# Will this change to a Trainium2 kernel pass its check?

The kernel runs 4 model parts in a row (eva02, gmlpl, whispd, pythia410) on the 8 cores of one Trainium2 chip. It is written with Tile and Bass and kept as a source tree under src/, which a build step joins into one file. The check builds it, runs it in the instruction-level simulator with the race detector on, and compares the outputs with a reference. The source before the change passes.

## The change

~~~diff
--- a/src/common/constants.py
+++ b/src/common/constants.py
@@ -15,21 +15,16 @@
         nc.vector.tensor_copy(self.ident[:], self.ident32[:])
         nc.vector.memset(self.ones[:], 1.0)
         nc.vector.memset(self.power[:], -0.5)
-        self.picks, self.own = {}, {}
-        for a, width, at in ((16, 80, 32), (12, 12, 0), (6, 6, 0)):
+        self.picks = {}
+        for a, width, at in ((16, 80, 32), (12, 12, 0)):
             wide = zone.take(f"pick{a}", [8 * a, width], BF16)
             self.picks[a] = (wide, at)
             if width > a:
                 nc.vector.memset(wide[:], 0.0)
             with nc.allow_low_precision("0 and 1 only"):
                 nc.vector.tensor_reduce(out=wide[:, at:at + a], in_=self.ident[:8 * a, :8 * a].rearrange("p (r j) -> p j r", r=8), axis=AX.X, op=Alu.add)
-        for a in (12, 6):
-            self.own[a] = zone.take(f"own{a}", [8 * a, a], BF16)
         self.half = zone.take("half", [96, 48], BF16)
     def select(self, env):
         nc = env.nc
-        me = env.rank_on(nc.gpsimd)
-        for a, tile in self.own.items():
-            nc.gpsimd.tensor_copy(tile[:], self.ident[:8 * a, bass.ds(me * a, a)])
-        nc.gpsimd.tensor_copy(self.half[:], self.ident[:96, bass.ds(me // 4 * 48, 48)])
+        nc.gpsimd.tensor_copy(self.half[:], self.ident[:96, bass.ds(env.rank_on(nc.gpsimd) // 4 * 48, 48)])
 
--- a/src/pythia410/config.py
+++ b/src/pythia410/config.py
@@ -2,7 +2,6 @@
 D = 1024
 KT = D // 128
 B = 48
-OWN = 6
 HD = 64
 COLS = 128
 PAST = 128
--- a/src/pythia410/output.py
+++ b/src/pythia410/output.py
@@ -1,6 +1,5 @@
 from concourse.mybir import AluOpType as Alu
 from concourse.mybir import ActivationFunctionType as Act
-from src.common.own import sum_rows
 from src.common.section import wait
 from src.pythia410 import config as c
 def up(env, s, p, bank, ready, free=None):
@@ -37,13 +36,21 @@
     s.keep([a, b], p.part, env.arena.pairs[pair])
 def finish(env, s, p, k, pair):
     nc = env.nc
-    ps = env.arena.pair(pair, 512, c.OWN)
-    residual = [(k.ones[:, :c.OWN], p.brow[1]), (k.own[c.OWN][:], p.x)]
-    ticks = sum_rows(env, s, k, ps, p.land, c.OWN, 1, c.OWN, bias=p.brow[0][:], residual=residual)
+    ps, eye = env.arena.pair(pair, 512, c.B), k.ident[:c.B, :c.B]
+    ticks = []
+    for h in range(2):
+        cols = slice(h * 512, (h + 1) * 512)
+        for i in range(2):
+            nc.tensor.matmul(ps[:, h, :], lhsT=k.ones[:, :c.B], rhs=p.brow[i][:, cols], start=i == 0, stop=False)
+        nc.tensor.matmul(ps[:, h, :], lhsT=eye, rhs=p.x[:, cols], start=False, stop=False)
+    for h in range(2):
+        for r in range(8):
+            mm = nc.tensor.matmul(ps[:, h, :], lhsT=eye, rhs=p.parts[:, r, h * 512:(h + 1) * 512], start=False, stop=r == 7)
+        ticks.append(s.pe(mm))
     wait(nc.vector, ticks[0])
-    a = s.dve(nc.vector.tensor_copy(p.yown[:, 0:512], ps[:, 0, :]))
+    a = s.dve(nc.vector.tensor_copy(p.y[:, 0:512], ps[:, 0, :]))
     wait(nc.scalar, ticks[1])
-    b = s.act(nc.scalar.copy(p.yown[:, 512:1024], ps[:, 1, :]))
-    s.keep(ticks[1], p.land, p.x, *p.brow, k.picks[c.OWN][0], k.own[c.OWN], k.ones)
-    s.keep([a, b], p.yown, env.arena.pairs[pair])
+    b = s.act(nc.scalar.copy(p.y[:, 512:1024], ps[:, 1, :]))
+    s.keep(ticks[1], p.parts, p.x, *p.brow, k.ident, k.ones)
+    s.keep([a, b], p.y, env.arena.pairs[pair])
 
--- a/src/pythia410/plan.py
+++ b/src/pythia410/plan.py
@@ -29,6 +29,9 @@
         vec = [(n, s("pythia410_" + n), 128) for n in ("g_a", "b_a", "g_m", "b_m", "b_up")]
         self.cols = Columns(env, zone, "p", 6, vec)
         assert zone.at <= env.whisp_kept
+        zone.rewind(env.whisp_kept)
+        self.parts = t("p_parts", [c.B, 8, c.D])
+        assert zone.at <= env.whisp_outputs
         zone.rewind(env.whisp_outputs)
         self.wup = t("p_wup", [128, c.KT, c.FF])
         self.wdown = t("p_wdown", [128, c.FK, c.D])
@@ -37,11 +40,10 @@
         zone.rewind(env.main_free)
         t = zone.take
         self.part = t("p_part", [c.B, c.D])
-        self.land = t("p_land", [c.B, 1, c.D])
+        self.xn = t("p_xn", [c.B, c.D])
         assert zone.at <= env.whisp_y[0]
         zone.rewind(env.whisp_y[1])
         self.x = t("p_x", [c.B, c.D])
-        self.xn = t("p_xn", [c.B, c.D])
         self.ln = NormBuffers(zone, "p_ln", c.B, c.D, k.power)
         self.rt = t("p_rt", [c.B, 4, 4, c.ROT], F32)
         self.qkv = t("p_qkv", [c.B, 3, c.COLS])
@@ -53,6 +55,5 @@
         self.pn = t("p_pn", [1, 2 * c.B])
         self.new = t("p_new", [128, c.B], F32)
         self.mixt = t("p_mixt", [128, c.B])
-        self.yown = t("p_yown", [c.OWN, c.D])
         self.y = t("p_y", [c.B, c.D])
 
--- a/src/pythia410/project.py
+++ b/src/pythia410/project.py
@@ -4,21 +4,14 @@
 from src.common.section import wait
 from src.common.warm import warm
 from src.pythia410 import config as c
-def enter(env, s, p, k, y, pair, free=None):
+def enter(env, s, p, k, y):
     nc = env.nc
-    ps = env.arena.pair(pair, 512, c.B)
-    pick = k.ident[:96, 48:96]
-    wait(nc.tensor, free)
-    t0 = s.pe(nc.tensor.matmul(ps[:, 0, :], lhsT=pick, rhs=y[:, 0:512], start=True, stop=True))
-    nc.tensor.matmul(ps[:, 1, 0:256], lhsT=pick, rhs=y[:, 512:768], start=True, stop=True)
-    t1 = s.pe(nc.tensor.matmul(ps[:, 1, 256:512], lhsT=pick, rhs=y[:, 0:256], start=True, stop=True))
-    t = row_stats(env, s, p.ln, [(ps[:, h, :], tick) for h, tick in enumerate((t0, t1))], c.EPS)
-    for h in range(2):
-        wait(nc.scalar, p.ln.read[h])
-        copied = s.act(nc.scalar.copy(p.x[:, h * 512:(h + 1) * 512], ps[:, h, :]))
-    done = row_apply(env, s, p.ln, p.xn[:], p.x[:], [t, copied])
-    s.keep(t1, y)
-    s.keep(copied, env.arena.pairs[pair])
+    nc.gpsimd.tensor_copy(p.x[:, 768:1024], y[:, 0:256])
+    again = s.pool(nc.gpsimd.tensor_copy(p.x[:, 512:768], y[:, 512:768]))
+    t = s.dve(nc.vector.tensor_copy(p.x[:, 0:512], y[:, 0:512]))
+    t = row_stats(env, s, p.ln, [(p.x[:, 0:512], t), (p.x[:, 512:1024], again)], c.EPS)
+    done = row_apply(env, s, p.ln, p.xn[:], p.x[:], t)
+    s.keep([s.now("dve"), again], y)
     s.keep(done, p.x)
     return done
 def activations(env, s, p, k, banks, ready, free=None):
--- a/src/pythia410/steps.py
+++ b/src/pythia410/steps.py
@@ -6,7 +6,7 @@
 def tokens(env, k, p, y, idle=0, pieces=1):
     with Section(env, "pythia_in") as s:
         env.fill.idle(s, idle, pieces)
-        u = project.enter(env, s, p, k, y, 0)
+        u = project.enter(env, s, p, k, y)
         warm(env, s, k, 8)
         prime(env, s, k, Act.Gelu_apprx_tanh)
         ha, hm = project.activations(env, s, p, k, (4, 6), u)
--- a/src/schedule.py
+++ b/src/schedule.py
@@ -100,54 +100,52 @@
         m.scatter(eb.part[:], a=16)
     with meet(env, "a", w.pays[:], env.y1[0:2]) as m:
         whisp.cross_attend(env, k, w)
-        m.scatter(w.pay[:], "R (S a) n -> S a R n", a=wc.OWN)
+        m.gather(w.pay[:], STATS)
         gmlp.finish(env, k, g, "a", ea.out, 1)
         m.gather(ga.out[:], TO_DRAM, a=16)
     gmlp.store(env, ga)
     pload.keys(env, q, stream, pcache.CHUNKS, after=w.fm)
-    with meet(env, "a", w.xn[:]) as m:
-        whisp.join(env, k, w)
-        m.gather(w.xn2[:], whisp.TO_ALL)
     with meet(env, "b", gb.rows[:], env.y0[2:5]) as m:
         eva.finish(env, k, e, "b", 1)
         gmlp.norm_rows(env, g, "b", eb.out)
         m.gather(gb.xn[:], SPREAD, a=16)
         m.gather(eb.out[:], TO_DRAM, a=16)
+    pload.values(env, q, stream)
+    pload.rows(env, q, stream)
+    with meet(env, "a", w.parts[:]) as m:
+        whisp.join(env, k, w)
+        m.gather(w.pd[:], STATS)
+    whisp.other_half(env, w)
     pcache.clear(env, q)
-    pload.values(env, q, stream, after=w.cmixt)
-    pload.rows(env, q, stream)
     pload.ffn_weights(env, q, stream)
     pcache.pieces(env, q, k, env.fill, pcache.CHUNKS)
-    with meet(env, "a", w.land[:, 0, :]) as m:
-        whisp.feed_forward(env, k, w)
-        m.scatter(w.pd[:], whisp.TO_OWNERS, a=wc.OWN)
     eva.store(env, eb)
     with meet(env, "b", gb.st_all[:]) as m:
         gmlp.project_in(env, k, g, "b")
         m.gather(gb.st_rows[:], STATS)
-    with meet(env, "a", w.y[:]) as m:
-        whisp.finish(env, k, w)
-        m.gather(w.y2own[:], whisp.TO_ALL)
-    gmlp.project_main(env, k, g, "b")
+    whisp.finish(env, k, w, 1)
     pcache.tables(env, q)
     eva.columns(env, k, q.cols)
     eva.pieces(env, len(env.fill.left))
+    with meet(env, "a", w.parts[:]) as m:
+        m.gather(w.pd0[:], STATS)
+    gmlp.project_main(env, k, g, "b")
     with meet(env, "b", gb.land[:]) as m:
         gmlp.mix(env, k, g, "b")
         gmlp.partials(env, k, g, "b")
         m.scatter(gb.part[:], a=16)
-    with meet(env, "a", q.land[:, 0, :]) as m:
-        pythia.tokens(env, k, q, w.y)
-        m.scatter(q.part[:], whisp.TO_OWNERS, a=pc.OWN)
+    whisp.finish(env, k, w, 0)
+    whisp.store(env, w, 1)
+    whisp.store(env, w, 0)
+    with meet(env, "a", q.parts[:]) as m:
+        pythia.tokens(env, k, q, w.y[1])
+        m.gather(q.part[:], STATS)
     with meet(env, "b", env.y1[2:4]) as m:
         gmlp.finish(env, k, g, "b", eb.out, 1)
         m.gather(gb.out[:], TO_DRAM, a=16)
-    whisp.store(env, w)
-    with meet(env, "a", q.y[:]) as m:
-        pythia.finish(env, k, q)
-        m.gather(q.yown[:], whisp.TO_ALL)
+    pythia.finish(env, k, q)
+    pythia.store(env, q)
     gmlp.store(env, gb)
-    pythia.store(env, q)
 def run(tc, ins, outs):
     env = Env(tc, ins, outs, ZONES)
     nc = env.nc
--- a/src/whispd/cross_attention.py
+++ b/src/whispd/cross_attention.py
@@ -48,7 +48,7 @@
     neg, tot = stats[:, :, :, 0:3], stats[:, :, :, 3:6]
     view = lambda i, n: p.fm[:, i, :n * 12].rearrange("p (i j s) -> p i j s", i=n, j=4)
     low, w, den = view(0, 1), view(1, 2), view(2, 1)
-    both = [c.OWN, 2, 4, 3]
+    both = [c.T, 2, 4, 3]
     def dve(inst):
         t = s.dve(inst)
         wait(nc.vector, t)
@@ -62,7 +62,7 @@
     dve(nc.vector.reciprocal(p.fm[:, 3, :12], p.fm[:, 2, :12]))
     dve(nc.vector.tensor_tensor(out=w, in0=w, in1=view(3, 1).to_broadcast(both), op=Alu.mult))
     for i in range(2):
-        share = p.fm[:, 1, i * 12:(i + 1) * 12].rearrange("p (j h) -> p j h", j=4).unsqueeze(3).to_broadcast([c.OWN, 4, 3, 64])
+        share = p.fm[:, 1, i * 12:(i + 1) * 12].rearrange("p (j h) -> p j h", j=4).unsqueeze(3).to_broadcast([c.T, 4, 3, 64])
         heads = p.pays[:, 4 * i:4 * i + 4, :c.COLS // 2].bitcast(BF16).rearrange("p j (h e) -> p j h e", h=3)
         t = s.dve(nc.vector.tensor_tensor(out=p.cmix[:, i, :].rearrange("p (j h e) -> p j h e", j=4, h=3), in0=heads, in1=share, op=Alu.mult))
     wait(nc.vector, t)
@@ -71,13 +71,13 @@
     return done
 def turn_mix(env, s, p, k, bank, ready, free=None):
     nc = env.nc
-    ps = env.arena.bank16(bank, c.KT * c.OWN).rearrange("p (k t) -> p k t", k=c.KT)
+    ps = env.arena.bank16(bank, c.KT * c.T).rearrange("p (k t) -> p k t", k=c.KT)
     wait(nc.tensor, ready, free)
     for kt in range(c.KT):
-        tr = nc.tensor.transpose(ps[:, kt, :], p.cmix[:, 0, kt * 128:(kt + 1) * 128], k.ident[:c.OWN, :c.OWN])
+        tr = nc.tensor.transpose(ps[:, kt, :], p.cmix[:, 0, kt * 128:(kt + 1) * 128], k.ident[:c.T, :c.T])
     t = s.pe(tr)
     wait(nc.vector, t)
-    u = s.dve(nc.vector.tensor_copy(p.cmixt[:], ps))
+    u = s.dve(nc.vector.tensor_copy(p.mixt[:], ps))
     s.keep(t, p.cmix, k.ident)
     s.keep(u, *env.arena.homes([bank]))
     return u
--- a/src/whispd/ffn.py
+++ b/src/whispd/ffn.py
@@ -15,21 +15,42 @@
     s.keep(t, p.ht, p.wup)
     s.keep(out[-1], p.cols.cols)
     return out
-def down_partial(env, s, p, pair, ready, free=None):
+def down_partial(env, s, p, pair, half, out, ready, free=None):
     nc = env.nc
-    ps = env.arena.pair(pair, 384, c.T)
+    ps = env.arena.pair(pair, 384, c.HALF)
     wait(nc.tensor, free)
     ticks = []
     for h in range(2):
         for m in range(c.FK):
             wait(nc.tensor, ready[m] if h == 0 else None)
-            mm = nc.tensor.matmul(ps[:, h, :], lhsT=p.hid[:, m, :], rhs=p.wdown[:, m, h * 384:(h + 1) * 384], start=m == 0, stop=m == c.FK - 1)
+            mm = nc.tensor.matmul(ps[:, h, :], lhsT=p.hid[:, m, half * c.HALF:(half + 1) * c.HALF], rhs=p.wdown[:, m, h * 384:(h + 1) * 384], start=m == 0, stop=m == c.FK - 1)
         ticks.append(s.pe(mm))
     wait(nc.vector, ticks[0])
-    a = s.dve(nc.vector.tensor_copy(p.pd[:, 0:384], ps[:, 0, :]))
+    a = s.dve(nc.vector.tensor_copy(out[:, 0:384], ps[:, 0, :]))
     wait(nc.scalar, ticks[1])
-    b = s.act(nc.scalar.copy(p.pd[:, 384:768], ps[:, 1, :]))
+    b = s.act(nc.scalar.copy(out[:, 384:768], ps[:, 1, :]))
     s.keep(ticks[-1], p.hid, p.wdown)
-    s.keep([a, b], p.pd, env.arena.pairs[pair])
+    s.keep([a, b], out, env.arena.pairs[pair])
+    return [a, b]
+def finish(env, s, p, k, pair, half, free=None):
+    nc, pick = env.nc, k.ident[:c.T, half * c.HALF:(half + 1) * c.HALF]
+    ps = env.arena.pair(pair, 384, c.HALF)
+    wait(nc.tensor, free)
+    ticks = []
+    for h in range(2):
+        cols = slice(h * 384, (h + 1) * 384)
+        nc.tensor.matmul(ps[:, h, :], lhsT=k.ones[:, :c.HALF], rhs=p.brow[2][:, cols], start=True, stop=False)
+        for part in (p.oh, p.ol):
+            nc.tensor.matmul(ps[:, h, :], lhsT=pick, rhs=part[:, cols], start=False, stop=False)
+    for h in range(2):
+        for r in range(8):
+            mm = nc.tensor.matmul(ps[:, h, :], lhsT=k.ident[:c.HALF, :c.HALF], rhs=p.parts[:, r, h * 384:(h + 1) * 384], start=False, stop=r == 7)
+        ticks.append(s.pe(mm))
+    wait(nc.vector, ticks[0])
+    a = s.dve(nc.vector.tensor_copy(p.y[half][:, 0:384], ps[:, 0, :]))
+    wait(nc.scalar, ticks[1])
+    b = s.act(nc.scalar.copy(p.y[half][:, 384:768], ps[:, 1, :]))
+    s.keep(ticks[-1], p.oh, p.ol, p.brow[2], p.parts, k.ident, k.ones)
+    s.keep([a, b], p.y[half], env.arena.pairs[pair])
     return [a, b]
 
--- a/src/whispd/plan.py
+++ b/src/whispd/plan.py
@@ -12,18 +12,21 @@
         self.wcq = t("w_wcq", [128, c.KT, c.COLS])
         self.wup = t("w_wup", [128, c.KT, c.FF])
         self.wdown = t("w_wdown", [128, c.FK, c.D])
+        self.brow = [None, None, t("w_brow2", [1, c.D])]
+        env.whisp_parts = a["side"].at
         self.ckt = [t(f"w_ckt{g}", [n, c.SRC]) for g, (_, n) in enumerate(c.GROUPS)]
         self.cv = t("w_cv", [128, c.ST, c.COLS])
         self.bv = t("w_bv", [1, 2, c.COLS])
-        self.brow = [t(f"w_brow{i}", [1, c.D]) for i in range(3)]
+        self.brow[:2] = [t(f"w_brow{i}", [1, c.D]) for i in range(2)]
         self.mask = t("w_mask", [c.T, c.T])
-        self.pay = t("w_pay", [c.T, c.PAY], F32)
-        at = a["side"].at
-        self.pd = t("w_pd", [c.T, c.D])
-        self.y2own = t("w_y2own", [c.OWN, c.D])
-        a["side"].rewind(at)
         self.hi = t("w_hi", [c.T, c.D])
         self.lo = t("w_lo", [c.T, c.D])
+        at = a["side"].at
+        a["side"].rewind(env.whisp_parts)
+        self.parts = t("w_parts", [c.HALF, 8, c.D])
+        assert a["side"].at <= at
+        a["side"].rewind(at)
+        self.pay = t("w_pay", [c.T, c.PAY], F32)
         at = env.whisp_outputs = a["side"].at
         self.mem = t("w_mem", [128, c.ST, c.D])
         self.memt = t("w_memt", [128, c.KT, c.SRC])
@@ -46,18 +49,20 @@
         at = zone.at
         self.mix = t("w_mix", [c.HALF, c.COLS])
         zone.rewind(at)
-        self.pays = t("w_pays", [c.OWN, 8, c.PAY], F32)
+        self.pays = t("w_pays", [c.T, 8, c.PAY], F32)
+        zone.rewind(at)
+        self.pd0 = t("w_pd0", [c.HALF, c.D])
         zone.rewind(at)
         self.x0 = t("w_x0", [c.OWN, c.D])
         self.y1 = t("w_y1", [c.OWN, c.D])
-        self.xn2 = t("w_xn2", [c.OWN, c.D])
-        at = zone.at
-        self.y = t("w_y", [c.T, c.D])
-        env.whisp_y = at, zone.at
-        zone.rewind(at)
+        self.pd = t("w_pd", [c.HALF, c.D])
+        start = zone.at
+        self.y = [t(f"w_yh{i}", [c.HALF, c.D]) for i in range(2)]
+        env.whisp_y = start, zone.at
+        zone.rewind(start)
         self.xb = t("w_xb", [c.T, c.D])
         self.xn = t("w_xn", [c.T, c.D])
-        self.ln = [NormBuffers(zone, f"w_ln{i}", n, c.D, k.power) for i, n in enumerate((c.T, c.T, c.OWN))]
+        self.ln = [NormBuffers(zone, f"w_ln{i}", n, c.D, k.power) for i, n in enumerate((c.T, c.T, c.T))]
         self.ht = t("w_ht", [128, c.KT, c.T])
         self.q = [t(f"w_q{g}", [n, c.T]) for g, (_, n) in enumerate(c.GROUPS)]
         self.kt = [t(f"w_kt{g}", [n, c.T]) for g, (_, n) in enumerate(c.GROUPS)]
@@ -67,10 +72,9 @@
         self.p = t("w_p", [c.HALF, c.HEADS, c.T])
         self.pt = t("w_pt", [c.T, c.HEADS, c.HALF])
         self.mixt = t("w_mixt", [128, c.KT, c.T])
-        self.cmixt = t("w_cmixt", [128, c.KT, c.OWN])
-        self.oh = t("w_oh", [c.OWN, c.D])
-        self.ol = t("w_ol", [c.OWN, c.D])
-        self.fm = t("w_fm", [c.OWN, 4, 24], F32)
+        self.oh = t("w_oh", [c.T, c.D])
+        self.ol = t("w_ol", [c.T, c.D])
+        self.fm = t("w_fm", [c.T, 4, 24], F32)
         zone = env.arena["wave_a"]
         t, start = zone.take, env.block_diagonal
         zone.rewind(start)
@@ -78,7 +82,7 @@
         zone.rewind(start)
         self.cp = [t(f"w_cp{h}", [c.T, c.SRC]) for h in range(2)]
         zone.rewind(start)
-        self.cmix = t("w_cmix", [c.OWN, 2, c.D])
+        self.cmix = t("w_cmix", [c.T, 2, c.D])
         self.cpt = [t(f"w_cpt{h}", [128, c.ST, c.T]) for h in range(2)]
         zone.rewind(start)
 
--- a/src/whispd/steps.py
+++ b/src/whispd/steps.py
@@ -1,8 +1,7 @@
 from concourse.mybir import ActivationFunctionType as Act
 from src.common.norm import row_norm
-from src.common.own import sum_rows
-from src.common.section import Section, wait
-from src.common.warm import prime, warm
+from src.common.section import Section
+from src.common.warm import prime
 from src.whispd import config as c
 from src.whispd import cross_attention, enter, ffn, self_attention
 from src.whispd.block import back, heads_t, norm_sum, turn
@@ -45,39 +44,25 @@
         env.fill.idle(s, idle, pieces)
         prime(env, s, k, Act.Exp)
         t = cross_attention.join(env, s, p)
+        u = cross_attention.turn_mix(env, s, p, k, 4, t)
+        ps, eye = a.pair(0, 384, c.T), k.ident[:c.T, :c.T]
+        ticks = back(env, s, k, ps, c.T, p.mixt, p.wco, p.brow[1], [(eye, p.hi), (eye, p.lo)], u)
+        s.keep(ticks[-1], p.mixt, p.wco, p.brow[1], p.hi, p.lo, k.ident, k.ones)
+        t, low = norm_sum(env, s, p.ln[2], ps, ticks, p.oh, p.ol, p.xn)
         env.fill.idle(s, 6)
-        u = cross_attention.turn_mix(env, s, p, k, 4, t)
-        ps = a.pair(0, 384, c.OWN)
-        mine = k.own[c.OWN][:]
-        ticks = back(env, s, k, ps, c.OWN, p.cmixt, p.wco, p.brow[1], [(mine, p.hi), (mine, p.lo)], u)
-        s.keep(ticks[-1], p.cmixt, p.wco, p.brow[1], p.hi, p.lo, k.own[c.OWN], k.ones)
-        t, low = norm_sum(env, s, p.ln[2], ps, ticks, p.oh, p.ol, p.xn2)
-        env.fill.idle(s, 6)
-        s.keep(t, p.xn2)
         s.keep(low, a.pairs[0])
-def feed_forward(env, k, p, idle=0, pieces=1):
-    with Section(env, "whisp_ffn") as s:
-        env.fill.idle(s, idle, pieces)
-        ready = turn(env, s, p, k, p.xn, p.ht, (4, 6), "g_m", "b_m", None)
+        ready = turn(env, s, p, k, p.xn, p.ht, (4, 6), "g_m", "b_m", t)
         s.keep(s.now("pe"), p.xn)
         prime(env, s, k, Act.Gelu_apprx_tanh)
-        hid = ffn.up(env, s, p, (0, 1, 2), ready)
-        warm(env, s, k, 2)
-        ffn.down_partial(env, s, p, 2, hid, ready)
-        s.keep(hid, env.arena.pairs[0], env.arena.pairs[1])
-def finish(env, k, p, idle=0, pieces=1):
-    nc, a = env.nc, env.arena
+        hid = ffn.up(env, s, p, (2, 3, 0), [ready, low])
+        ffn.down_partial(env, s, p, 2, 1, p.pd, hid, ready)
+        s.keep(hid, a.pairs[0], a.pairs[1], p.hid)
+def other_half(env, p):
+    with Section(env, "whisp_half") as s:
+        ffn.down_partial(env, s, p, 2, 0, p.pd0, [None] * c.FK)
+def finish(env, k, p, half):
     with Section(env, "whisp_out") as s:
-        env.fill.idle(s, idle, pieces)
-        ps = a.pair(0, 384, c.OWN)
-        eye = k.ident[:c.OWN, :c.OWN]
-        ticks = sum_rows(env, s, k, ps, p.land, c.OWN, 1, c.OWN, bias=p.brow[2][:], residual=[(eye, p.oh), (eye, p.ol)])
-        s.keep(ticks[-1], p.land, p.oh, p.ol, p.brow[2], k.picks[c.OWN][0], k.ident, k.ones)
-        wait(nc.vector, ticks[0])
-        x = s.dve(nc.vector.tensor_copy(p.y2own[:, 0:384], ps[:, 0, :]))
-        wait(nc.scalar, ticks[1])
-        y = s.act(nc.scalar.copy(p.y2own[:, 384:768], ps[:, 1, :]))
-        s.keep([x, y], p.y2own, a.pairs[0])
-def store(env, p):
-    env.nc.sync.dma_start(out=env.outs[2][:, :], in_=p.y[:])
+        ffn.finish(env, s, p, k, 1, half)
+def store(env, p, half):
+    env.nc.sync.dma_start(out=env.outs[2][half * c.HALF:(half + 1) * c.HALF, :], in_=p.y[half][:])
 
~~~

## Review

The change rewrites where whisp and pythia tiles lie and swaps scatter exchanges for gathers. This read of src/whispd/plan.py is to show the order of the side, zone and wave_a tiles before the change: which offsets do the rewinds start from, and which tiles overlap?

~~~text
$ cat -n src/whispd/plan.py | sed -n '1,80p'
1	from src.common.arena import BF16, F32
2	from src.common.columns import Columns
3	from src.common.norm import NormBuffers
4	from src.whispd import config as c
5	class Plan:
6	    def __init__(self, env, k):
7	        a, s = env.arena, env.src
8	        t = a["side"].take
9	        self.wckv = t("w_wckv", [128, c.KT, 2, c.COLS])
10	        self.wqkv = t("w_wqkv", [128, c.KT, 3, c.COLS])
11	        env.whisp_kept = a["side"].at
12	        self.wcq = t("w_wcq", [128, c.KT, c.COLS])
13	        self.wup = t("w_wup", [128, c.KT, c.FF])
14	        self.wdown = t("w_wdown", [128, c.FK, c.D])
15	        self.ckt = [t(f"w_ckt{g}", [n, c.SRC]) for g, (_, n) in enumerate(c.GROUPS)]
16	        self.cv = t("w_cv", [128, c.ST, c.COLS])
17	        self.bv = t("w_bv", [1, 2, c.COLS])
18	        self.brow = [t(f"w_brow{i}", [1, c.D]) for i in range(3)]
19	        self.mask = t("w_mask", [c.T, c.T])
20	        self.pay = t("w_pay", [c.T, c.PAY], F32)
21	        at = a["side"].at
22	        self.pd = t("w_pd", [c.T, c.D])
23	        self.y2own = t("w_y2own", [c.OWN, c.D])
24	        a["side"].rewind(at)
25	        self.hi = t("w_hi", [c.T, c.D])
26	        self.lo = t("w_lo", [c.T, c.D])
27	        at = env.whisp_outputs = a["side"].at
28	        self.mem = t("w_mem", [128, c.ST, c.D])
29	        self.memt = t("w_memt", [128, c.KT, c.SRC])
30	        end = a["side"].at
31	        a["side"].rewind(at)
32	        self.wo = t("w_wo", [128, c.KT, c.D])
33	        self.wco = t("w_wco", [128, c.KT, c.D])
34	        assert a["side"].at == end
35	        self.hid = t("w_hid", [128, c.FK, c.T])
36	        self.land = t("w_land", [c.T, 1, c.D])
37	        vec = [(n, s("whispd_" + n), 128) for n in ("g_a", "b_a", "g_c", "b_c", "g_m", "b_m", "b_up")]
38	        for n in ("b_q", "b_k", "b_cq", "b_ck"):
39	            vec += [(f"{n}{g}", env.ins["whispd_" + n][x:x + m], m) for g, (x, m) in enumerate(c.GROUPS)]
40	        self.cols = Columns(env, a["side"], "w", 6, vec)
41	        self.tokens(env, k)
42	    def tokens(self, env, k):
43	        zone = env.arena["main"]
44	        zone.rewind(env.main_free)
45	        t = zone.take
46	        at = zone.at
47	        self.mix = t("w_mix", [c.HALF, c.COLS])
48	        zone.rewind(at)
49	        self.pays = t("w_pays", [c.OWN, 8, c.PAY], F32)
50	        zone.rewind(at)
51	        self.x0 = t("w_x0", [c.OWN, c.D])
52	        self.y1 = t("w_y1", [c.OWN, c.D])
53	        self.xn2 = t("w_xn2", [c.OWN, c.D])
54	        at = zone.at
55	        self.y = t("w_y", [c.T, c.D])
56	        env.whisp_y = at, zone.at
57	        zone.rewind(at)
58	        self.xb = t("w_xb", [c.T, c.D])
59	        self.xn = t("w_xn", [c.T, c.D])
60	        self.ln = [NormBuffers(zone, f"w_ln{i}", n, c.D, k.power) for i, n in enumerate((c.T, c.T, c.OWN))]
61	        self.ht = t("w_ht", [128, c.KT, c.T])
62	        self.q = [t(f"w_q{g}", [n, c.T]) for g, (_, n) in enumerate(c.GROUPS)]
63	        self.kt = [t(f"w_kt{g}", [n, c.T]) for g, (_, n) in enumerate(c.GROUPS)]
64	        self.v = t("w_v", [c.T, c.COLS])
65	        self.neg = t("w_neg", [c.T, c.HEADS], F32)
66	        self.sum = t("w_sum", [c.T, c.HEADS], F32)
67	        self.p = t("w_p", [c.HALF, c.HEADS, c.T])
68	        self.pt = t("w_pt", [c.T, c.HEADS, c.HALF])
69	        self.mixt = t("w_mixt", [128, c.KT, c.T])
70	        self.cmixt = t("w_cmixt", [128, c.KT, c.OWN])
71	        self.oh = t("w_oh", [c.OWN, c.D])
72	        self.ol = t("w_ol", [c.OWN, c.D])
73	        self.fm = t("w_fm", [c.OWN, 4, 24], F32)
74	        zone = env.arena["wave_a"]
75	        t, start = zone.take, env.block_diagonal
76	        zone.rewind(start)
77	        self.mg = t("w_mg", [c.HALF, 8, c.COLS])
78	        zone.rewind(start)
79	        self.cp = [t(f"w_cp{h}", [c.T, c.SRC]) for h in range(2)]
80	        zone.rewind(start)
~~~

Plan.py puts w_pd and w_hi at one offset after w_pay. This read of src/schedule.py is to show the unchanged order of meets, loads and streams.

~~~text
$ cat -n src/schedule.py | sed -n '1,80p'
1	from concourse import mybir
2	from concourse.mybir import dt
3	from src.common.constants import Constants
4	from src.common.env import Env
5	from src.common.exchange import SPREAD, STATS, meet
6	from src.common.stream import Stream
7	from src.common.warm import Fill
8	from src.eva02 import config as ec
9	from src.eva02 import load as eload
10	from src.eva02 import steps as eva
11	from src.eva02.attention import Pipeline
12	from src.eva02.plan import Plan as EvaPlan
13	from src.gmlpl import config as gc
14	from src.gmlpl import load as gload
15	from src.gmlpl import steps as gmlp
16	from src.gmlpl.plan import Plan as GmlpPlan
17	from src.pythia410 import cache as pcache
18	from src.pythia410 import config as pc
19	from src.pythia410 import load as pload
20	from src.pythia410 import steps as pythia
21	from src.pythia410.plan import Plan as PythiaPlan
22	from src.whispd import config as wc
23	from src.whispd import enter as wenter
24	from src.whispd import load as wload
25	from src.whispd import steps as whisp
26	from src.whispd.source import Source
27	from src.whispd.plan import Plan as WhispPlan
28	ZONES = (("const", 1792), ("front", 43520), ("main", 22528), ("wave_a", 33920), ("wave_b", 44288), ("side", 58496), ("link", 8192))
29	ORDERED = {mybir.EngineType.PE, mybir.EngineType.Activation, mybir.EngineType.DVE, mybir.EngineType.Pool}
30	TO_DRAM = "R (b a) d -> S b (R a) d"
31	def program(env, k, stream, e, g, w, q):
32	    ea, eb, ga, gb = e.w["a"], e.w["b"], g.w["a"], g.w["b"]
33	    pa, pb = Pipeline(env, e, k, "a", 2), Pipeline(env, e, k, "b", 2)
34	    e.cols2.clear(env)
35	    w.cols.clear(env)
36	    eload.first(env, e, stream)
37	    wload.mask(env, w)
38	    eload.second(env, e, stream)
39	    wload.source(env, w, stream)
40	    eva.project(env, k, e)
41	    eload.third(env, e, stream)
42	    eva.columns(env, k, e.cols2, w.cols)
43	    Source(env, w, k, env.fill)
44	    with meet(env, "a", ea.land[:]) as m:
45	        eva.attend(env, pa)
46	        m.scatter(ea.part[:], a=16)
47	    k.select(env)
48	    with meet(env, "a", ea.rows[:]) as m:
49	        eva.attend(env, pb, 3)
50	        eva.own_rows(env, k, e, "a", pb, 4)
51	        m.gather(ea.xn[:], SPREAD, a=16)
52	    with meet(env, "b", eb.land[:]) as m:
53	        eva.attend(env, pb)
54	        m.scatter(eb.part[:], a=16)
55	    with meet(env, "a", ea.st_all[:]) as m:
56	        eva.gate(env, k, e, "a")
57	        m.gather(ea.st_rows[:], STATS)
58	    gload.weights(env, g, stream, after=ea.ht)
59	    with meet(env, "b", eb.rows[:]) as m:
60	        eva.own_rows(env, k, e, "b", 2, 4)
61	        m.gather(eb.xn[:], SPREAD, a=16)
62	    with meet(env, "a", ea.land[:]) as m:
63	        eva.down(env, k, e, "a")
64	        m.scatter(ea.part[:], a=16)
65	    wload.attention_weights(env, w, stream, after=ea.mv)
66	    eva.gate(env, k, e, "b", [0])
67	    with meet(env, "a", ga.rows[:], env.y0[0:2]) as m:
68	        eva.finish(env, k, e, "a", 2)
69	        gmlp.norm_rows(env, g, "a", ea.out, 6)
70	        m.gather(ga.xn[:], SPREAD, a=16)
71	        m.gather(ea.out[:], TO_DRAM, a=16)
72	    eva.gate(env, k, e, "b", [1])
73	    gmlp.ahead(env, k, g)
74	    with meet(env, "a", ga.st_all[:]) as m:
75	        gmlp.project_in(env, k, g, "a", 4)
76	        m.gather(ga.st_rows[:], STATS)
77	    wload.ffn_weights(env, w, stream, after=ga.ht)
78	    wenter.residual_rows(env, w)
79	    eva.store(env, ea)
80	    gmlp.project_main(env, k, g, "a")
~~~

Schedule.py line 5 takes meet from src/common/exchange.py. This read asks how meet, gather and scatter move rows and which landing shapes and patterns they need.

~~~text
$ cat -n src/common/exchange.py | sed -n '1,20p'
1	from contextlib import contextmanager
2	from src.common.env import GROUPS
3	SCATTER = "R (S a) b n -> S (R a) b n"
4	SPREAD = "R (b a) n -> S (R a) b n"
5	STATS = "R p f -> S p R f"
6	class Meeting:
7	    def __init__(self, cc, dsts):
8	        self.cc, self.left = cc, list(zip(dsts, cc.sems))
9	    def send(self, src, **word):
10	        dst, sem = self.left.pop(0)
11	        inc = self.cc.remote_dma_broadcast_einops(dst, src, remote_sem=sem, **word)
12	        self.cc.wait_inc(sem, inc, acquire=[dst])
13	    def gather(self, src, pattern, **sizes):
14	        self.send(src, repeat=pattern, sizes=sizes or None)
15	    def scatter(self, src, pattern=SCATTER, **sizes):
16	        self.send(src, rearrange=pattern, sizes=sizes)
17	@contextmanager
18	def meet(env, stream, *dsts):
19	    with env.tc.collective(replica_groups=GROUPS, shared_outs=list(dsts), sems=len(dsts), stream=stream) as cc:
20	        yield Meeting(cc, dsts)
~~~

Exchange.py lines 9 to 12 pair each send with a destination and semaphore. This read of src/whispd/config.py asks for the numbers T, HALF, OWN, PAY, COLS, FF and SRC that fix the tile sizes in bytes.

~~~text
$ cat -n src/whispd/config.py | sed -n '1,25p'
1	ALL8 = ("core_a", "core_b", "hbm")
2	HEADS4 = ("core_b", "hbm")
3	D = 768
4	KT = D // 128
5	T = 96
6	HALF = 48
7	OWN = 12
8	HEADS = 3
9	HD = 64
10	COLS = HEADS * HD
11	GROUPS = ((0, 128), (128, 64))
12	SRC = 768
13	ST = SRC // 128
14	FF = 384
15	FK = FF // 128
16	PAY = COLS // 2 + 6
17	EPS = 1e-5
18	MASK = -1e30
19	ON_ACT = (4, 5)
20	SHARDS = {"whispd_w_up": (None, ALL8), "whispd_b_up": (ALL8,), "whispd_w_down": (ALL8, None), "whispd_mem": ("core_a", None)}
21	for _n in ("q", "k", "v", "cq", "ck", "cv"):
22	    SHARDS["whispd_w_" + _n] = (None, HEADS4)
23	    SHARDS["whispd_b_" + _n] = (HEADS4,)
24	def head_rows(h):
25	    return (0, 64 * h) if h < 2 else (1, 0)
~~~

This read of src/whispd/cross_attention.py asks how w_pay, w_pays, w_fm and w_cmix are indexed, so that the move from owned rows to all rows can be checked.

~~~text
$ cat -n src/whispd/cross_attention.py | sed -n '1,80p'
1	from concourse.mybir import AluOpType as Alu
2	from concourse.mybir import ActivationFunctionType as Act
3	from src.common.arena import BF16
4	from src.common.env import AX
5	from src.common.section import wait
6	from src.whispd import config as c
7	def attend(env, s, p, k, queries):
8	    nc, a = env.nc, env.arena
9	    stats = p.pay[:, c.COLS // 2:]
10	    out = a.bank(6, c.COLS, c.T).rearrange("p (h e) -> p h e", h=c.HEADS)
11	    scored, expd, turned, copied = [], [], [], []
12	    def scores(h):
13	        g, r = c.head_rows(h)
14	        ps = a.pair(h % 2, 384, c.T)
15	        wait(nc.tensor, queries, expd[h - 2] if h > 1 else None)
16	        for i in range(2):
17	            mm = nc.tensor.matmul(ps[:, i, :], lhsT=p.q[g][r:r + 64, :], rhs=p.ckt[g][r:r + 64, i * 384:(i + 1) * 384], start=True, stop=True)
18	        scored.append(s.pe(mm))
19	        wait(nc.vector, scored[h])
20	        top = s.dve(nc.vector.tensor_reduce(out=stats[:, h:h + 1], in_=ps, axis=AX.XY, op=Alu.max, negate=True))
21	        wait(nc.scalar, top, turned[h - 2] if h > 1 else None)
22	        expd.append(s.act(nc.scalar.activation(out=p.cp[h % 2][:].rearrange("p (i n) -> p i n", i=2), in_=ps, func=Act.Exp, bias=stats[:, h:h + 1], accum_out=stats[:, 3 + h:4 + h])))
23	    def turn(h):
24	        pt = a.bank16(4 + h % 2, c.ST * c.T).rearrange("p (s t) -> p s t", s=c.ST)
25	        wait(nc.tensor, expd[h], copied[h - 2] if h > 1 else None)
26	        for i in range(c.ST):
27	            tr = nc.tensor.transpose(pt[:, i, :], p.cp[h % 2][:, i * 128:(i + 1) * 128], k.ident[:c.T, :c.T])
28	        turned.append(s.pe(tr))
29	        wait(nc.vector, turned[h], valued[h - 2] if h > 1 else None)
30	        copied.append(s.dve(nc.vector.tensor_copy(p.cpt[h % 2][:], pt)))
31	    valued = []
32	    def values(h):
33	        wait(nc.tensor, copied[h])
34	        for i in range(c.ST):
35	            mm = nc.tensor.matmul(out[:, h, :], lhsT=p.cpt[h % 2][:, i, :], rhs=p.cv[:, i, h * 64:(h + 1) * 64], start=i == 0, stop=i == c.ST - 1)
36	        valued.append(s.pe(mm))
37	    scores(0), scores(1), turn(0), scores(2), values(0), turn(1), values(1), turn(2), values(2)
38	    wait(nc.vector, expd)
39	    r = s.dve(nc.vector.reciprocal(p.sum[:], stats[:, 3:6]))
40	    wait(nc.vector, r, valued[-1])
41	    done = s.dve(nc.vector.tensor_tensor(out=p.pay[:, :c.COLS // 2].bitcast(BF16).rearrange("p (h e) -> p h e", h=c.HEADS), in0=out, in1=p.sum[:].unsqueeze(2).to_broadcast([c.T, c.HEADS, 64]), op=Alu.mult))
42	    s.keep(valued[-1], *p.q, *p.ckt, p.cv, *p.cp, *p.cpt, k.ident)
43	    s.keep(done, p.pay, p.sum, *a.pairs)
44	    return done
45	def join(env, s, p):
46	    nc = env.nc
47	    stats = p.pays[:, :, c.COLS // 2:].rearrange("p (i j) s -> p i j s", i=2)
48	    neg, tot = stats[:, :, :, 0:3], stats[:, :, :, 3:6]
49	    view = lambda i, n: p.fm[:, i, :n * 12].rearrange("p (i j s) -> p i j s", i=n, j=4)
50	    low, w, den = view(0, 1), view(1, 2), view(2, 1)
51	    both = [c.OWN, 2, 4, 3]
52	    def dve(inst):
53	        t = s.dve(inst)
54	        wait(nc.vector, t)
55	        return t
56	    dve(nc.vector.tensor_tensor(out=low, in0=neg[:, 0:1], in1=neg[:, 1:2], op=Alu.min))
57	    t = dve(nc.vector.tensor_tensor(out=w, in0=low.to_broadcast(both), in1=neg, op=Alu.subtract))
58	    wait(nc.scalar, t)
59	    wait(nc.vector, s.act(nc.scalar.activation(out=p.fm[:, 1, :], in_=p.fm[:, 1, :], func=Act.Exp)))
60	    dve(nc.vector.tensor_tensor(out=w, in0=w, in1=tot, op=Alu.mult))
61	    dve(nc.vector.tensor_tensor(out=den, in0=w[:, 0:1], in1=w[:, 1:2], op=Alu.add))
62	    dve(nc.vector.reciprocal(p.fm[:, 3, :12], p.fm[:, 2, :12]))
63	    dve(nc.vector.tensor_tensor(out=w, in0=w, in1=view(3, 1).to_broadcast(both), op=Alu.mult))
64	    for i in range(2):
65	        share = p.fm[:, 1, i * 12:(i + 1) * 12].rearrange("p (j h) -> p j h", j=4).unsqueeze(3).to_broadcast([c.OWN, 4, 3, 64])
66	        heads = p.pays[:, 4 * i:4 * i + 4, :c.COLS // 2].bitcast(BF16).rearrange("p j (h e) -> p j h e", h=3)
67	        t = s.dve(nc.vector.tensor_tensor(out=p.cmix[:, i, :].rearrange("p (j h e) -> p j h e", j=4, h=3), in0=heads, in1=share, op=Alu.mult))
68	    wait(nc.vector, t)
69	    done = s.dve(nc.vector.tensor_tensor(out=p.cmix[:, 0, :], in0=p.cmix[:, 0, :], in1=p.cmix[:, 1, :], op=Alu.add))
70	    s.keep(done, p.pays, p.fm)
71	    return done
72	def turn_mix(env, s, p, k, bank, ready, free=None):
73	    nc = env.nc
74	    ps = env.arena.bank16(bank, c.KT * c.OWN).rearrange("p (k t) -> p k t", k=c.KT)
75	    wait(nc.tensor, ready, free)
76	    for kt in range(c.KT):
77	        tr = nc.tensor.transpose(ps[:, kt, :], p.cmix[:, 0, kt * 128:(kt + 1) * 128], k.ident[:c.OWN, :c.OWN])
78	    t = s.pe(tr)
79	    wait(nc.vector, t)
80	    u = s.dve(nc.vector.tensor_copy(p.cmixt[:], ps))
~~~

The changed join reads brow[1], hi and lo on PE, which w_parts would cover; hazards: that overlap, pd over pays, parts reused. This asks in which lib file and lines collective and its context are defined.

~~~text
$ grep -rnE 'class TileCollective|def collective|def replica_group_handshake|def wait_inc|def remote_dma_broadcast_einops|def open\(' lib/concourse
(library or docs, not printed)
~~~

The search pointed to lib/concourse/tile.py lines 603 and 2266 for the collective context. This read asks, at line 2266 on, when the entry signal goes out and what of shared_outs it waits for.

~~~text
$ cat -n lib/concourse/tile.py | sed -n '2266,2345p'
(library or docs, not printed)
~~~

The read at line 2266 stopped at 2345. This read goes on from there and asks whether the signal waits for accesses to shared_outs traced inside the context, or for earlier ones alone.

~~~text
$ cat -n lib/concourse/tile.py | sed -n '2345,2424p'
(library or docs, not printed)
~~~

This read of src/whispd/block.py asks which tiles back, norm_sum and turn read and keep, since the changed join runs them with T rows on ln[2] and w_mixt.

~~~text
$ cat -n src/whispd/block.py | sed -n '1,65p'
1	from concourse.mybir import AluOpType as Alu
2	from concourse.mybir import ActivationFunctionType as Act
3	from src.common.norm import row_apply, row_stats
4	from src.common.section import wait
5	from src.whispd import config as c
6	def halves(t):
7	    return t.rearrange("p (h n) -> p h n", h=2)
8	def turn(env, s, p, k, src, dst, banks, gain, bias, ready, free=None):
9	    nc, rows = env.nc, src.shape[0]
10	    wait(nc.tensor, ready, free)
11	    out = []
12	    for kts, bank, on_act in ((tuple(kt for kt in range(c.KT) if kt not in c.ON_ACT), banks[0], False), (c.ON_ACT, banks[1], True)):
13	        ps = env.arena.bank16(bank, len(kts) * rows).rearrange("p (k r) -> p k r", r=rows)
14	        for i, kt in enumerate(kts):
15	            tr = nc.tensor.transpose(ps[:, i, :], src[:, kt * 128:(kt + 1) * 128], k.ident[:rows, :rows])
16	        t = s.pe(tr)
17	        wait(nc.scalar if on_act else nc.vector, t)
18	        for i, kt in enumerate(kts):
19	            if on_act:
20	                u = s.act(nc.scalar.activation(out=dst[:, kt, :], in_=ps[:, i, :], func=Act.Identity, scale=p.cols(gain, kt), bias=p.cols(bias, kt)))
21	            else:
22	                u = s.dve(nc.vector.tensor_scalar(out=dst[:, kt, :], in0=ps[:, i, :], scalar1=p.cols(gain, kt), scalar2=p.cols(bias, kt), op0=Alu.mult, op1=Alu.add))
23	            out.append(u)
24	        s.keep(u, *env.arena.homes([bank]), p.cols.cols)
25	    s.keep(t, k.ident)
26	    return out
27	def norm_sum(env, s, buf, ps, ticks, hi, lo, xn):
28	    nc = env.nc
29	    t = row_stats(env, s, buf, [(ps[:, h, :], ticks[h]) for h in range(2)], c.EPS)
30	    wait(nc.scalar, buf.read)
31	    high = s.act(nc.scalar.copy(halves(hi[:]), ps))
32	    done = row_apply(env, s, buf, halves(xn[:]), ps, [t, high])
33	    low = s.dve(nc.vector.tensor_tensor(out=halves(lo[:]), in0=ps, in1=halves(hi[:]), op=Alu.subtract))
34	    s.keep(low, hi, lo)
35	    return done, low
36	def heads_t(env, s, p, dst, w, ht, banks, name, scale=1.0, cols=None, ready=None, free=None):
37	    nc, n = env.nc, ht.shape[2]
38	    out = []
39	    wait(nc.tensor, free, ready)
40	    for g, (x, m) in enumerate(c.GROUPS):
41	        ps = env.arena.bank(banks[g], n, m)
42	        for kt in range(c.KT):
43	            mm = nc.tensor.matmul(ps, lhsT=w[:, kt, x:x + m], rhs=ht[:, kt, :], start=kt == 0, stop=kt == c.KT - 1)
44	        wait(nc.vector, s.pe(mm))
45	        src = ps if cols is None else ps[:, cols]
46	        t = s.dve(nc.vector.tensor_scalar(out=dst[g][:, :src.shape[-1]], in0=src, scalar1=p.cols(f"{name}{g}"), scalar2=scale, op0=Alu.add, op1=Alu.mult))
47	        s.keep(t, *env.arena.homes([banks[g]]))
48	        out.append(t)
49	    return out
50	def back(env, s, k, ps, rows, at, w, row, residuals, ready, free=None):
51	    nc = env.nc
52	    wait(nc.tensor, free)
53	    ticks = []
54	    for h in range(2):
55	        cols = slice(h * 384, (h + 1) * 384)
56	        nc.tensor.matmul(ps[:, h, :], lhsT=k.ones[:, :rows], rhs=row[:, cols], start=True, stop=False)
57	        for lhs, rhs in residuals:
58	            nc.tensor.matmul(ps[:, h, :], lhsT=lhs, rhs=rhs[:, cols], start=False, stop=False)
59	    wait(nc.tensor, ready)
60	    for h in range(2):
61	        cols = slice(h * 384, (h + 1) * 384)
62	        for kt in range(c.KT):
63	            mm = nc.tensor.matmul(ps[:, h, :], lhsT=at[:, kt, :], rhs=w[:, kt, cols], start=False, stop=kt == c.KT - 1)
64	        ticks.append(s.pe(mm))
65	    return ticks
~~~

Tile.py lines 2353 to 2355 have the barrier's first step carry the shared APs, except on HBM pairs, where the second does; block.py lines 57 and 58 read hi and lo in the body. What does the signal wait for?

~~~text
$ cat -n lib/concourse/tile.py | sed -n '2425,2500p'
(library or docs, not printed)
~~~

For groups that are not HBM pairs, tile.py lines 2480 to 2487 release shared_aps in the first entry signal. Steps.py and output.py used k.own and k.picks before the change, and a left user of k.own or of picks[6] would likely fail the build. Which lines of src use k.own or picks?

~~~text
$ grep -rnE 'k\.own\b|k\.picks|self\.own\b|sum_rows\(|TO_ALL|TO_OWNERS' src
src/gmlpl/output.py:25:    ticks = sum_rows(env, s, k, ps, w.land, c.OWN, w.n, 16, bias=p.bout[:], residual=x, free=free)
src/gmlpl/output.py:26:    s.keep(ticks[-1], w.land, p.bout, k.picks[16][0], k.ident, k.ones)
src/schedule.py:86:        m.scatter(g.part3[:], whisp.TO_OWNERS, a=wc.OWN)
src/schedule.py:91:        m.gather(w.y1[:], whisp.TO_ALL)
src/schedule.py:110:        m.gather(w.xn2[:], whisp.TO_ALL)
src/schedule.py:123:        m.scatter(w.pd[:], whisp.TO_OWNERS, a=wc.OWN)
src/schedule.py:130:        m.gather(w.y2own[:], whisp.TO_ALL)
src/schedule.py:141:        m.scatter(q.part[:], whisp.TO_OWNERS, a=pc.OWN)
src/schedule.py:148:        m.gather(q.yown[:], whisp.TO_ALL)
src/common/constants.py:18:        self.picks, self.own = {}, {}
src/common/constants.py:27:            self.own[a] = zone.take(f"own{a}", [8 * a, a], BF16)
src/common/constants.py:32:        for a, tile in self.own.items():
src/common/own.py:3:    wide, at = k.picks[a]
src/common/own.py:5:def sum_rows(env, s, k, ps, land, rows, n, a, bias=None, residual=None, free=None, extra=None):
src/whispd/steps.py:9:TO_OWNERS = "R (S a) n -> S (R a) n"
src/whispd/steps.py:10:TO_ALL = "R a n -> S (R a) n"
src/whispd/steps.py:51:        mine = k.own[c.OWN][:]
src/whispd/steps.py:53:        s.keep(ticks[-1], p.cmixt, p.wco, p.brow[1], p.hi, p.lo, k.own[c.OWN], k.ones)
src/whispd/steps.py:74:        ticks = sum_rows(env, s, k, ps, p.land, c.OWN, 1, c.OWN, bias=p.brow[2][:], residual=[(eye, p.oh), (eye, p.ol)])
src/whispd/steps.py:75:        s.keep(ticks[-1], p.land, p.oh, p.ol, p.brow[2], k.picks[c.OWN][0], k.ident, k.ones)
src/whispd/enter.py:12:    ticks = sum_rows(env, s, k, ps, p.land, c.OWN, 1, c.OWN, bias=bias[:], residual=p.x0, free=free)
src/whispd/enter.py:13:    s.keep(ticks[-1], p.land, p.x0, bias, k.picks[c.OWN][0], k.ident, k.ones)
src/pythia410/output.py:41:    residual = [(k.ones[:, :c.OWN], p.brow[1]), (k.own[c.OWN][:], p.x)]
src/pythia410/output.py:42:    ticks = sum_rows(env, s, k, ps, p.land, c.OWN, 1, c.OWN, bias=p.brow[0][:], residual=residual)
src/pythia410/output.py:47:    s.keep(ticks[1], p.land, p.x, *p.brow, k.picks[c.OWN][0], k.own[c.OWN], k.ones)
src/build.py:67:        self.own = bound(n for n in self.tree.body if n not in self.drop)
src/build.py:71:        if name in self.own:
src/build.py:93:            if not local(n.id) and (n.id in self.own or n.id in self.names):
src/build.py:110:        if isinstance(n, (ast.FunctionDef, ast.AsyncFunctionDef, ast.ClassDef)) and not local(n.name) and n.name in self.own:
src/eva02/plan.py:48:        self.name, self.slots, self.own, self.n = w, c.WAVES[w], own, n
src/eva02/own.py:11:    ticks = sum_rows(env, s, k, ps, w.land, w.own, w.n, 16, bias=p.brow[0][:], residual=w.xo, free=free)
src/eva02/own.py:12:    s.keep(ticks[-1], w.land, w.xo, p.brow[0], k.picks[16][0], k.ident, k.ones)
src/eva02/own.py:24:    ticks = sum_rows(env, s, k, ps, w.land, w.own, w.n, 16, bias=p.brow[1][:], free=free)
src/eva02/own.py:25:    s.keep(ticks[-1], w.land, p.brow[1], k.picks[16][0], k.ones)
~~~

Tile.py lines 2481 to 2488 tie release to the entry signal; no refusal of a later read in the body was shown there. This read of tile.py line 727 asks whether wait_inc orders peers' writes behind body reads.

~~~text
$ cat -n lib/concourse/tile.py | sed -n '727,800p'
(library or docs, not printed)
~~~

By tile.py lines 727 to 782, what this core later does with a buffer named in acquire= waits for the arrivals; they show nothing holding a peer's write behind reads traced in the body. Does the check on the changed kernel report an unordered access, and on which tile?

## Verdict

1. The change lands all eight cores' down products in w_parts (side zone, after w_brow2) and opens meet(w.parts) before whisp.join, which now also runs the feed-forward.
2. Sizes from whispd/config.py, counted from whisp_parts: ckt 3072, cv 2304, bv 768, brow0 and brow1 3072, mask 192 bytes; hi spans 9408 to 10944, lo 10944 to 12480. w_parts takes 8*768*2 = 12288 bytes, so it covers brow1, hi and most of lo on partitions 0 to 47. The assert holds.
3. Before, that meet shared w_xn, apart from these bytes, and join read hi, lo and brow[1] freely.
4. Now tile.py 2480-2488, for groups that are not HBM pairs, sends the first ready signal at entry with shared_outs in release=. It covers earlier accesses, while back (block.py 56-58) reads brow1, hi and lo inside the body, after the signal. A peer that passed the barrier may send its pd without hearing that these reads are done; wait_inc makes later local accesses to the buffers in acquire= wait for the arrivals, which does not hold back the peer's write. This fires: data race.
5. Other hazards: pd over pays (3072 to 3264) is ordered by join's ticks. The q.parts meet (16384 bytes from whisp_kept) opens after finish(1) and finish(0), and the second w.parts meet after finish(1), with no body read of their bytes seen. p_part and p_xn end at 4096, under whisp_y at 4608. The picks[6] and own users go with the change.
6. Open, weighed lower: a build refusal of step 4, and the queue order of the moved loads.

Forecast: data race.

## The check

~~~text
tile_stack_eva02_gmlpl_whispd_pythia410.py: 48 modules, 2359 lines
E   concourse.bass_interp.WorkerRaceCondition: Worker process crashed during simulation: 1 (exit code 1), 2 (exit code 1), 3 (exit code 1), 4 (exit code 1), 5 (exit code 1), 7 (exit code 1), 8 (exit code 1)
E   Worker 1 raised bass_rust.RaceCondition: Multi-core race on timed_kernel/w_parts_266: prior op issued by core 0, current op issued by core 5 (detected on core 0)
E   WRITE(timed_kernel/w_parts_266) without proper synchronization with prior op READ(timed_kernel/w_brow1_262) which is core 0 PE instruction #958, but this WRITE is only synchronized with core 0 PE instructions through #947.
E   Prior Instruction I-2766 :  PE Matmult wait:S[DMAHOSTGEN2_88]>=144 out=[dt.float32@banks0_set:[[1024, 96], [1, 384]]] in=[dt.bfloat16@timed_kernel/w_brow1_262_set:[[768, 1], [1, 384]], dt.bfloat16@timed_kernel/ones_row_99_set:[[128, 1], [1, 96]]] start_tensor_calc=True stop_tensor_calc=False tile_size=(32, 128) tile_position=(0, 0)  layer=timed_kernel
E   Current Instruction I-2880 :  PL RemoteDMABroadcastHostgenTriggerAnt wait:S[monotonic_255]>=R[Pool_monotonic_255_cnt] out=[dt.bfloat16@timed_kernel/w_parts_266_set:[[6144, 48], [1, 6144]]] in=[dt.bfloat16@timed_kernel/w_pd_281_set:[[768, 48], [1, 768]]] contiguous_bytes=1536 remote_sem=120 remote_sem_name=collective_3_88 local_sem_update=SyncUpdate(sync_type='semaphore', id=130, ant_name='DMAHOSTGEN3_88', update_mode='sem-add-imm', update_value=16, update_reg=None) src_stride_d=0 src_stride_i=262144 src_stride_j=0 dst_stride_s=1536 dst_stride_i=262144 dst_stride_j=0 dim_i=48 dim_j=1 dst_shared=False cce=0 cce_dtype=0 replica_group_size=8 port_peer_only=False  layer=timed_kernel
E   Prior READ AP: PhysicalAccessPattern(ap=[[768, 1], [1, 384]], offset=0, dtype=dt.bfloat16, dynamic_ap_info=None, memref='timed_kernel/w_brow1_262', memsetref='timed_kernel/w_brow1_262_set', shape_register=None, bass_ap=None)
E   Current WRITE AP: PhysicalAccessPattern(ap=[[6144, 48], [1, 768]], offset=3840, dtype=dt.bfloat16, dynamic_ap_info=None, memref='timed_kernel/w_parts_266', memsetref='timed_kernel/w_parts_266_set', shape_register=None, bass_ap=None)
E   Shadow view of prior READ:1617
E   Shadow view of current WRITE:1704
E   Prior Instruction Traceback:
E     File "test_sim_stack_eva02_gmlpl_whispd_pythia410.py", line 1161, in test_tile_stack_eva02_gmlpl_whispd_pythia410
E       _rtest()
E     File "test_sim_stack_eva02_gmlpl_whispd_pythia410.py", line 867, in test_tile_stack_eva02_gmlpl_whispd_pythia410
E       _ret = tile_stack_eva02_gmlpl_whispd_pythia410_kernel(tc, ins, outs)
E     File "src/main.py:9, in tile_stack_eva02_gmlpl_whispd_pythia410_kernel
E       schedule__run(tc, ins, outs)
E     File "src/schedule.py:161, in schedule__run
E       schedule__program(env, k, stream, e, g, w, q)
E     File "src/schedule.py:116, in schedule__program
E       whispd_steps__join(env, k, w)
E     File "src/whispd/steps.py:49, in whispd_steps__join
E       ticks = whispd_block__back(env, s, k, ps, whispd_config__T, p.mixt, p.wco, p.brow[1], [(eye, p.hi), (eye, p.lo)], u)
E     File "src/whispd/block.py:56, in whispd_block__back
E       nc.tensor.matmul(ps[:, h, :], lhsT=k.ones[:, :rows], rhs=row[:, cols], start=True, stop=False)
E   Current Instruction Traceback:
E     File "test_sim_stack_eva02_gmlpl_whispd_pythia410.py", line 1161, in test_tile_stack_eva02_gmlpl_whispd_pythia410
E       _rtest()
E     File "test_sim_stack_eva02_gmlpl_whispd_pythia410.py", line 867, in test_tile_stack_eva02_gmlpl_whispd_pythia410
E       _ret = tile_stack_eva02_gmlpl_whispd_pythia410_kernel(tc, ins, outs)
E     File "src/main.py:9, in tile_stack_eva02_gmlpl_whispd_pythia410_kernel
E       schedule__run(tc, ins, outs)
E     File "src/schedule.py:161, in schedule__run
E       schedule__program(env, k, stream, e, g, w, q)
E     File "src/schedule.py:117, in schedule__program
E       m.gather(w.pd[:], common_exchange__STATS)
E     File "src/common/exchange.py:14, in gather
E       self.send(src, repeat=pattern, sizes=sizes or None)
E     File "src/common/exchange.py:11, in send
E       inc = self.cc.remote_dma_broadcast_einops(dst, src, remote_sem=sem, **word)
E     File "concourse/tile.py", line 989, in remote_dma_broadcast_einops
E     File "concourse/bass.py", line 830, in remote_dma_broadcast_einops
E   (The other workers' errors are in this exception's `raised`, and on stderr.)
1 failed
~~~

## Finding the cause

The check raised RaceCondition between the PE read of w_brow1 at block.py line 56 and the pd gather's write of w_parts. This read asks where the changed schedule opens that meet against join.

~~~text
$ cat -n src/schedule.py | sed -n '98,150p'
98	    with meet(env, "b", eb.land[:]) as m:
99	        eva.down(env, k, e, "b")
100	        m.scatter(eb.part[:], a=16)
101	    with meet(env, "a", w.pays[:], env.y1[0:2]) as m:
102	        whisp.cross_attend(env, k, w)
103	        m.gather(w.pay[:], STATS)
104	        gmlp.finish(env, k, g, "a", ea.out, 1)
105	        m.gather(ga.out[:], TO_DRAM, a=16)
106	    gmlp.store(env, ga)
107	    pload.keys(env, q, stream, pcache.CHUNKS, after=w.fm)
108	    with meet(env, "b", gb.rows[:], env.y0[2:5]) as m:
109	        eva.finish(env, k, e, "b", 1)
110	        gmlp.norm_rows(env, g, "b", eb.out)
111	        m.gather(gb.xn[:], SPREAD, a=16)
112	        m.gather(eb.out[:], TO_DRAM, a=16)
113	    pload.values(env, q, stream)
114	    pload.rows(env, q, stream)
115	    with meet(env, "a", w.parts[:]) as m:
116	        whisp.join(env, k, w)
117	        m.gather(w.pd[:], STATS)
118	    whisp.other_half(env, w)
119	    pcache.clear(env, q)
120	    pload.ffn_weights(env, q, stream)
121	    pcache.pieces(env, q, k, env.fill, pcache.CHUNKS)
122	    eva.store(env, eb)
123	    with meet(env, "b", gb.st_all[:]) as m:
124	        gmlp.project_in(env, k, g, "b")
125	        m.gather(gb.st_rows[:], STATS)
126	    whisp.finish(env, k, w, 1)
127	    pcache.tables(env, q)
128	    eva.columns(env, k, q.cols)
129	    eva.pieces(env, len(env.fill.left))
130	    with meet(env, "a", w.parts[:]) as m:
131	        m.gather(w.pd0[:], STATS)
132	    gmlp.project_main(env, k, g, "b")
133	    with meet(env, "b", gb.land[:]) as m:
134	        gmlp.mix(env, k, g, "b")
135	        gmlp.partials(env, k, g, "b")
136	        m.scatter(gb.part[:], a=16)
137	    whisp.finish(env, k, w, 0)
138	    whisp.store(env, w, 1)
139	    whisp.store(env, w, 0)
140	    with meet(env, "a", q.parts[:]) as m:
141	        pythia.tokens(env, k, q, w.y[1])
142	        m.gather(q.part[:], STATS)
143	    with meet(env, "b", env.y1[2:4]) as m:
144	        gmlp.finish(env, k, g, "b", eb.out, 1)
145	        m.gather(gb.out[:], TO_DRAM, a=16)
146	    pythia.finish(env, k, q)
147	    pythia.store(env, q)
148	    gmlp.store(env, gb)
149	def run(tc, ins, outs):
150	    env = Env(tc, ins, outs, ZONES)
~~~

The schedule read shows meet(w.parts) opened at line 115, ahead of join at line 116. This read of the changed src/whispd/steps.py asks at which ticks join keeps brow[1], hi and lo, as a signal traced after join with w_parts in release= would likely wait for these.

~~~text
$ cat -n src/whispd/steps.py | sed -n '38,70p'
38	        qs = heads_t(env, s, p, p.q, p.wcq, p.ht, (2, 3), "b_cq", 0.125, ready=ready)
39	        s.keep(s.now("pe"), p.wcq, p.ht)
40	        cross_attention.attend(env, s, p, k, [qs, low])
41	def join(env, k, p, idle=0, pieces=1):
42	    a = env.arena
43	    with Section(env, "whisp_join") as s:
44	        env.fill.idle(s, idle, pieces)
45	        prime(env, s, k, Act.Exp)
46	        t = cross_attention.join(env, s, p)
47	        u = cross_attention.turn_mix(env, s, p, k, 4, t)
48	        ps, eye = a.pair(0, 384, c.T), k.ident[:c.T, :c.T]
49	        ticks = back(env, s, k, ps, c.T, p.mixt, p.wco, p.brow[1], [(eye, p.hi), (eye, p.lo)], u)
50	        s.keep(ticks[-1], p.mixt, p.wco, p.brow[1], p.hi, p.lo, k.ident, k.ones)
51	        t, low = norm_sum(env, s, p.ln[2], ps, ticks, p.oh, p.ol, p.xn)
52	        env.fill.idle(s, 6)
53	        s.keep(low, a.pairs[0])
54	        ready = turn(env, s, p, k, p.xn, p.ht, (4, 6), "g_m", "b_m", t)
55	        s.keep(s.now("pe"), p.xn)
56	        prime(env, s, k, Act.Gelu_apprx_tanh)
57	        hid = ffn.up(env, s, p, (2, 3, 0), [ready, low])
58	        ffn.down_partial(env, s, p, 2, 1, p.pd, hid, ready)
59	        s.keep(hid, a.pairs[0], a.pairs[1], p.hid)
60	def other_half(env, p):
61	    with Section(env, "whisp_half") as s:
62	        ffn.down_partial(env, s, p, 2, 0, p.pd0, [None] * c.FK)
63	def finish(env, k, p, half):
64	    with Section(env, "whisp_out") as s:
65	        ffn.finish(env, s, p, k, 1, half)
66	def store(env, p, half):
67	    env.nc.sync.dma_start(out=env.outs[2][half * c.HALF:(half + 1) * c.HALF, :], in_=p.y[half][:])
~~~

Step 5 of the verdict did not list the tiles that pythia's body reads. This read of src/pythia410/steps.py asks what tokens calls inside meet(q.parts) and what store sends.

~~~text
$ cat -n src/pythia410/steps.py | sed -n '1,26p'
1	from concourse.mybir import ActivationFunctionType as Act
2	from src.common.section import Section
3	from src.common.warm import prime, warm
4	from src.pythia410 import attention, output, project
5	from src.pythia410 import config as c
6	def tokens(env, k, p, y, idle=0, pieces=1):
7	    with Section(env, "pythia_in") as s:
8	        env.fill.idle(s, idle, pieces)
9	        u = project.enter(env, s, p, k, y)
10	        warm(env, s, k, 8)
11	        prime(env, s, k, Act.Gelu_apprx_tanh)
12	        ha, hm = project.activations(env, s, p, k, (4, 6), u)
13	        got = project.qkv(env, s, p, k, 2, ha)
14	        u, v = attention.place(env, s, p, k, 4, got, ha)
15	        hid = output.up(env, s, p, 3, hm)
16	        prime(env, s, k, Act.Exp)
17	        x, y1 = attention.weights(env, s, p, k, (5, 6, 2), u, [hm, v, got])
18	        output.down(env, s, p, 0, hid)
19	        t = attention.values(env, s, p, k, (4, 5), x, y1, v)
20	        output.attention(env, s, p, 0, t)
21	def finish(env, k, p, idle=0, pieces=1):
22	    with Section(env, "pythia_out") as s:
23	        env.fill.idle(s, idle, pieces)
24	        output.finish(env, s, p, k, 1)
25	def store(env, p):
26	    env.nc.sync.dma_start(out=env.outs[3][:, :], in_=p.y[:])
~~~

The message named w_brow1 as the one prior read on core 0. This search of check.log asks which other prior reads the workers' race messages name against w_parts, and whether other tiles appear.

~~~text
$ grep -rnE 'without proper synchronization|Multi-core race' check.log
31:bass_rust.RaceCondition: Multi-core race on timed_kernel/w_parts_266: prior op issued by core 7, current op issued by core 5 (detected on core 7)
97:bass_rust.RaceCondition: Multi-core race on timed_kernel/w_parts_266: prior op issued by core 0, current op issued by core 5 (detected on core 0)
163:bass_rust.RaceCondition: Multi-core race on timed_kernel/w_parts_266: prior op issued by core 2, current op issued by core 5 (detected on core 2)
229:bass_rust.RaceCondition: Multi-core race on timed_kernel/w_parts_266: prior op issued by core 4, current op issued by core 5 (detected on core 4)
295:bass_rust.RaceCondition: Multi-core race on timed_kernel/w_parts_266: prior op issued by core 1, current op issued by core 5 (detected on core 1)
361:bass_rust.RaceCondition: Multi-core race on timed_kernel/w_parts_266: prior op issued by core 6, current op issued by core 5 (detected on core 6)
427:bass_rust.RaceCondition: Multi-core race on timed_kernel/w_parts_266: prior op issued by core 3, current op issued by core 5 (detected on core 3)
492:E   Worker 1 raised bass_rust.RaceCondition: Multi-core race on timed_kernel/w_parts_266: prior op issued by core 0, current op issued by core 5 (detected on core 0)
493:E   WRITE(timed_kernel/w_parts_266) without proper synchronization with prior op READ(timed_kernel/w_brow1_262) which is core 0 PE instruction #958, but this WRITE is only synchronized with core 0 PE instructions through #947.
~~~

Check.log has races on w_parts detected on seven cores and names w_brow1, read by PE instruction #958, as the prior access on core 0; the schedule's lines 115 to 117 open the meet before join. Steps.py line 50 keeps brow[1], hi and lo at back's last tick. Does the check pass with join traced ahead of the meet?

The race is core 5's gather of w_pd (schedule.py line 117) writing w_parts on a peer against that peer's PE read of w_brow1, the first matmul of back (block.py line 56, called from steps.py line 49). The change laid w_parts over ckt, cv, bv, brow0, brow1, mask, hi and most of lo, and schedule.py lines 115 and 116 open meet(w.parts) before whisp.join. The ready signal, which carries w_parts in release=, thus goes out behind earlier accesses but ahead of join's reads of brow1, hi and lo. A peer that has passed the barrier may send while these reads are pending; the message says the write is ordered with PE up to #947, yet the read is #958. Tracing join before the meet makes the signal wait for the tick kept at steps.py line 50.

~~~diff
--- a/src/schedule.py
+++ b/src/schedule.py
@@ -112,8 +112,8 @@
         m.gather(eb.out[:], TO_DRAM, a=16)
     pload.values(env, q, stream)
     pload.rows(env, q, stream)
+    whisp.join(env, k, w)
     with meet(env, "a", w.parts[:]) as m:
-        whisp.join(env, k, w)
         m.gather(w.pd[:], STATS)
     whisp.other_half(env, w)
     pcache.clear(env, q)
~~~

The build likely succeeds and the race on w_parts goes away, since the ready signal then follows back's last PE tick, at which brow1, hi and lo are kept. The outputs likely match the reference, so the check likely passes; the meet's barrier may overlap less of join.

~~~text
tile_stack_eva02_gmlpl_whispd_pythia410.py: 48 modules, 2359 lines
Relative error of output 0 in the simulator: 5.331e-03
Relative error of output 1 in the simulator: 6.437e-03
Relative error of output 2 in the simulator: 7.844e-03
Relative error of output 3 in the simulator: 8.276e-03
1 passed
~~~

The fix was run again with one part left out at a time (lines of the changed kernel):
- src/schedule.py:115: needed; without it: E   concourse.bass_interp.WorkerFailure: Worker process crashed during simulation: 3 (exit code 1), 5 (exit code 1), 8 (exit code 1)
- src/schedule.py:116: needed; without it: E   concourse.bass_interp.WorkerFailure: Worker process crashed during simulation: 1 (exit code 1), 2 (exit code 1), 3 (exit code 1), 4 (exit code 1), 5 (exit code 1), 6 (exit code 1), 7 (exit code 1)

## Why

In src/whispd/plan.py the change laid w_parts over w_brow1, w_hi and part of w_lo, while src/schedule.py opened meet(w.parts) before whisp.join. Join's reads of these tiles were thus traced after the meet had opened. The check raised RaceCondition: core 5's write of w_parts was synchronized with core 0's PE only through #947, while the read of w_brow1 in back (src/whispd/block.py line 56) was #958. With the placement unchanged and whisp.join traced before the meet, the check passed. The printed message names w_brow1, and the patch moved all of join, so no run isolates w_hi or w_lo.

In these versions the check failed with join inside a meet sharing bytes that join reads, and passed with join inside a meet sharing w_xn or traced before meet(w.parts).

Read before the verdict: src/whispd/plan.py:1-80, src/schedule.py:1-80, src/common/exchange.py:1-20, src/whispd/config.py:1-25, src/whispd/cross_attention.py:1-80, lib/concourse/tile.py:2266-2345, lib/concourse/tile.py:2345-2424, src/whispd/block.py:1-65, lib/concourse/tile.py:2425-2500, lib/concourse/tile.py:727-800.
